# Will this change to a Trainium2 kernel pass its check?

The kernel runs 3 model parts in a row (gemma1b, dsv2, olmo1) on the 8 cores of one Trainium2 chip. It is written with Tile and Bass and kept as a source tree under src/, which a build step joins into one file. The check builds it, runs it in the instruction-level simulator with the race detector on, and compares the outputs with a reference. The source before the change passes.

## The change

~~~diff
--- a/src/schedule.py
+++ b/src/schedule.py
@@ -42,8 +42,8 @@
     t = setup.place(nc, env.arena)
     with tc.manual_schedule():
         gemma_attention(env, g, d, t)
-        gemma_ffn(env, g, d)
-        dsv2_attention(env, d, g, o)
+        gemma_ffn(env, g, d, t)
+        dsv2_attention(env, d, g, o, t)
         dsv2_out(env, d, g, o)
         dsv2_ffn(env, d, o)
         tail(env, g, d, o, outs)
@@ -70,7 +70,6 @@
         stream.batch(*wo)
         lifts = g_layer.lift_loads(env, g)
         stream.run([load] for load in lifts[:2])
-        setup.load_rest(nc, env.ins, env.c, t)
         g_scores.run(env, g)
         g_mix.run(env, g)
         r.scatter(2, g.yhead0[:])
@@ -80,24 +79,25 @@
         stream.batch(lifts[2])
         r.gather(4, g.h20[:])
         r.gather(5, g.h21[:])
-        setup.fill_rest(nc, env.lanes, env.arena, env.c, t)
-def gemma_ffn(env, g, d):
+def gemma_ffn(env, g, d, t):
     stream = env.stream
     stream.gate(ahead=True)
     stream.run(g_layer.lower_loads(env, g))
     more = d_layer.attention_loads(env, d)
+    setup.load_rest(env.nc, env.ins, env.c, t)
     stream.batch(more["w_kv"])
     stream.batch(more["w_q"])
     d_ffn.prepare(env, d)
     g_ffn.first(env, g)
-def dsv2_attention(env, d, g, o):
+def dsv2_attention(env, d, g, o, t):
     nc, tc, stream = env.nc, env.tc, env.stream
     lifts = d_layer.lift_loads(env, d)
     with Round(tc, [g.sumsa0[:], g.sumsa1[:], d.hall0[:], d.hall1[:], d.latall[:]]) as r:
         r.scatter(0, g.parta0[:])
         r.scatter(1, g.parta1[:])
         d_layer.pack(env, d)
-        g_ffn.lift_piece(env, g, 0, 4)
+        g_ffn.lift_piece(env, g, 0, 3)
+        setup.fill_rest(nc, env.lanes, env.arena, env.c, t)
         nc.scalar.preload_act_table_set(LOG_EXP)
         g_fold.run(env, g, second=False)
         stream.gate()
@@ -109,7 +109,7 @@
         d_latent.run(env, d)
         r.gather(4, d.lat[:])
         nc.scalar.preload_act_table_set(GELU)
-        g_ffn.lift_piece(env, g, 4, 7)
+        g_ffn.lift_piece(env, g, 3, 7)
         d_keys.pack(env, d)
         d_queries.run(env, d)
         stream.gate()
~~~

## Review

The diff moves setup.load_rest from the Gemma attention round into gemma_ffn and setup.fill_rest into the DeepSeek round, and it cuts lift_piece at 3 where it was 4. Where are load_rest, fill_rest and lift_piece defined and called in src/?

~~~text
$ grep -rnE 'load_rest|fill_rest|lift_piece|setup\.' src
src/gemma1b/ffn.py:28:def lift_piece(env, m, first, last):
src/schedule.py:42:    t = setup.place(nc, env.arena)
src/schedule.py:53:    setup.load_first(nc, env.ins, env.c, t)
src/schedule.py:56:    setup.load_own(nc, env.ins, env.c, t, pid)
src/schedule.py:61:        setup.fill_norm(nc, env.lanes, env.arena, env.c, t)
src/schedule.py:64:        setup.fill_first(nc, env.lanes, env.arena, env.c, t)
src/schedule.py:67:        setup.mask(nc, env.lanes, env.c, t)
src/schedule.py:73:        setup.load_rest(nc, env.ins, env.c, t)
src/schedule.py:83:        setup.fill_rest(nc, env.lanes, env.arena, env.c, t)
src/schedule.py:100:        g_ffn.lift_piece(env, g, 0, 4)
src/schedule.py:112:        g_ffn.lift_piece(env, g, 4, 7)
src/schedule.py:139:    d_ffn.lift_piece(env, d, 0, 1)
src/schedule.py:147:        d_ffn.lift_piece(env, d, 1, 3)
src/schedule.py:164:            d_ffn.lift_piece(env, d, tile, tile + 1)
src/common/setup.py:40:def load_rest(nc, ins, c, t):
src/common/setup.py:58:    with lanes.section("setup.norm", [c.ident, c.gain, t.grow0, bank]) as s:
src/common/setup.py:83:    with lanes.section("setup.mask", [c.mask1, c.pos, t.key1, t.late]) as s:
src/common/setup.py:92:def fill_rest(nc, lanes, arena, c, t):
src/dsv2/ffn.py:48:def lift_piece(env, m, first, last):
~~~

The grep placed load_rest at src/common/setup.py line 40, fill_rest at line 92 and the Gemma lift_piece at src/gemma1b/ffn.py line 28. Which tiles does load_rest write, and where are they placed?

~~~text
$ cat -n src/common/setup.py | sed -n '1,80p'
1	import numpy as np
2	from concourse import bass, mybir
3	from src.common.arena import BF16, F32, WEIGHT, half
4	from src.common.consts import ALU, FAR, GAINS, LATER, LOG_EXP, ROWS
5	from src.common import tables
6	I32 = mybir.dt.int32
7	AT = WEIGHT + 138496
8	TEMPS = {
9	    "grow": (AT, [128, 128], BF16),
10	    "grow0": (AT + 11520, [128, 128], BF16),
11	    "key1": (AT + 256, [128, 8, 48], I32),
12	    "late": (AT + 8448, [128, 2, 384], F32),
13	    "own": (AT + 3328, [128, 2, 128], BF16),
14	    "query": (AT + 7424, [128, 2, 2, 128], BF16),
15	    "turns": (AT + 3840, [128, 256], F32),
16	    "grow2": (AT + 4864, [128, 128], BF16),
17	    "key2": (AT + 5120, [128, 8, 32], I32),
18	    "cs2": (AT + 6144, [128, 2, 2, 32], BF16),
19	    "cs2r": (AT + 6400, [128, 2, 2, 4, 32], BF16),
20	}
21	def place(nc, arena):
22	    t = arena.lay("setup", TEMPS)
23	    t.tables = nc.inline_tensor(np.concatenate([tables.identity(), tables.quarter_turn(32), tables.quarter_turn(64)], axis=1), "tables32")
24	    t.where = nc.inline_tensor(tables.positions(), "positions32")
25	    return t
26	def load_first(nc, ins, c, t):
27	    nc.scalar.preload_act_table_set(LOG_EXP)
28	    nc.scalar.dma_start(t.grow0[:9, :], ins["gemma1b_g_a"].rearrange("(r d) -> r d", d=128))
29	    for name, (first, rows, _, _) in GAINS.items():
30	        if 0 < first < LATER:
31	            nc.scalar.dma_start(t.grow[first - 9 : first - 9 + rows, :], ins[name].rearrange("(r d) -> r d", d=128))
32	def load_own(nc, ins, c, t, pid):
33	    for i, name in enumerate(("cos", "sin")):
34	        mine = ins["gemma1b_" + name].rearrange("(j c) d -> c j d", c=8)[bass.ds(pid, 1), :, :]
35	        nc.sync.dma_start(t.own[:48, i, :], mine.rearrange("o j d -> (o j) d"))
36	        tiles = ins["gemma1b_" + name].rearrange("(s k p) d -> s p k d", s=2, p=96)
37	        nc.sync.dma_start(t.query[:96, i, :, :], tiles[bass.ds(pid % 2, 1), :, :, :].rearrange("o p k d -> (o p) k d"))
38	    nc.sync.dma_start(c.pos[:, 2:6], t.where[:, bass.ds(pid * 4 + 2, 4)])
39	    nc.gpsimd.iota(t.key1[:], [[1, 8], [8, 48]], base=0, channel_multiplier=0)
40	def load_rest(nc, ins, c, t):
41	    nc.sync.dma_start(t.turns[:], t.tables[:, 128:384])
42	    nc.sync.dma_start(c.pos[:, 0:2], t.where[:, 0:2])
43	    for name, (first, rows, _, _) in GAINS.items():
44	        if first >= LATER:
45	            at = first - LATER
46	            nc.sync.dma_start(t.grow2[at : at + rows, :], ins[name].rearrange("(r d) -> r d", d=128))
47	    for row, name in ((92 - LATER, "olmo1_cos"), (93 - LATER, "olmo1_sin")):
48	        twice = ins[name][:, :].unsqueeze(1).to_broadcast([1, 2, 64])
49	        nc.sync.dma_start(t.grow2[row : row + 1, :].rearrange("p (r d) -> p r d", r=2), twice)
50	    for i, name in enumerate(("cos", "sin")):
51	        nc.sync.dma_start(t.cs2[:, i, :, :], ins["dsv2_" + name].rearrange("(q p) d -> p q d", p=128))
52	def gains(nc, dve, c, got, first, last):
53	    for at, count, added, factor in [*GAINS.values(), (92, 2, 0.0, 1.0)]:
54	        if first <= at < last:
55	            dve.up(nc.vector.tensor_scalar(c.gain[:, at : at + count], got[:, at - first : at - first + count], added, factor, ALU.add, ALU.mult))
56	def fill_norm(nc, lanes, arena, c, t):
57	    bank = arena.banks[1]
58	    with lanes.section("setup.norm", [c.ident, c.gain, t.grow0, bank]) as s:
59	        rows = s.pe.up(nc.tensor.transpose(half(bank)[:, 0:9], t.grow0[:9, :], c.ident[:9, :9]))
60	        nc.vector.wait_ge(s.pe.sem, rows)
61	        gains(nc, s.dve, c, half(bank), 0, 9)
62	def fill_first(nc, lanes, arena, c, t):
63	    b = arena.banks
64	    uses = [c.ident, c.gain, c.cos1, c.sin1, c.cosq, c.sinq, t.grow, t.own, t.query, b[0], b[2]]
65	    with lanes.section("setup", uses) as s:
66	        pe, act, dve = s.pe, s.act, s.dve
67	        count = LATER - 9
68	        rows = pe.up(nc.tensor.transpose(half(b[0])[:, 0:count], t.grow[:count, :], c.ident[:count, :count]))
69	        for i in range(2):
70	            last = nc.tensor.transpose(half(b[2])[:, 64 * i : 64 * i + 48], t.own[:48, i, :], c.ident[:48, :48])
71	            for k in range(2):
72	                at = 128 + 192 * i + 96 * k
73	                last = nc.tensor.transpose(half(b[2])[:, at : at + 96], t.query[:96, i, k, :], c.ident[:96, :96])
74	        own = pe.up(last)
75	        nc.scalar.wait_ge(pe.sem, own)
76	        nc.scalar.copy(c.cos1[:], half(b[2])[:, 0:48])
77	        nc.scalar.copy(c.sin1[:], half(b[2])[:, 64:112])
78	        nc.scalar.copy(c.cosq[:], half(b[2])[:, 128:320])
79	        act.up(nc.scalar.copy(c.sinq[:], half(b[2])[:, 320:512]))
80	        nc.vector.wait_ge(pe.sem, rows)
~~~

Lines 7 to 20 place the setup temporaries from WEIGHT plus 138496 on, and load_rest (40 to 51) writes t.turns, c.pos, t.grow2 and t.cs2 on the sync queue. What do lines 81 on show of fill_rest's uses list, banks, engines and outputs?

~~~text
$ cat -n src/common/setup.py | sed -n '81,140p'
81	        gains(nc, dve, c, half(b[0]), 9, LATER)
82	def mask(nc, lanes, c, t):
83	    with lanes.section("setup.mask", [c.mask1, c.pos, t.key1, t.late]) as s:
84	        dve = s.dve
85	        key = t.key1[:].rearrange("p c j -> p (c j)")
86	        for g in range(2):
87	            late = dve.up(nc.vector.tensor_scalar(t.late[:, g, :], key, c.pos[:, 2 + 2 * g : 3 + 2 * g], None, ALU.is_gt))
88	            nc.vector.wait_ge(dve.sem, late)
89	            out = dve.up(nc.vector.scalar_tensor_tensor(t.late[:, g, :], key, c.pos[:, 3 + 2 * g : 4 + 2 * g], t.late[:, g, :], ALU.is_le, ALU.add))
90	            nc.vector.wait_ge(dve.sem, out)
91	            dve.up(nc.vector.tensor_scalar(c.mask1[:, g, :], t.late[:, g, :], FAR, None, ALU.mult))
92	def fill_rest(nc, lanes, arena, c, t):
93	    b = arena.banks
94	    uses = [c.ident, c.ones32, c.turn32, c.turn64, c.gain, c.mask2, c.cos2, c.sin2, c.pos, t.turns, t.grow2, t.key2, t.cs2, t.cs2r, b[1], b[3]]
95	    with lanes.section("setup2", uses) as s:
96	        pe, act, dve, pool = s.pe, s.act, s.dve, s.pool
97	        keys = pool.up(nc.gpsimd.iota(t.key2[:], [[1, 8], [8, 32]], base=0, channel_multiplier=0))
98	        nc.vector.memset(c.ones32[:], 1.0)
99	        for i in range(2):
100	            wide = dve.up(nc.vector.tensor_copy(t.cs2r[:, i, :, :, :], t.cs2[:, i, :, :].unsqueeze(2).to_broadcast([128, 2, 4, 32])))
101	        dve.up(nc.vector.tensor_copy(c.turn32[:], t.turns[:, 0:128]))
102	        dve.up(nc.vector.tensor_copy(c.turn64[:], t.turns[:, 128:256]))
103	        more = ROWS - LATER
104	        rows = pe.up(nc.tensor.transpose(half(b[1])[:, 0:more], t.grow2[:more, :], c.ident[:more, :more]))
105	        nc.tensor.wait_ge(dve.sem, wide)
106	        for i in range(2):
107	            for q in range(2):
108	                last = nc.tensor.transpose(half(b[3])[:, 256 * i + 128 * q : 256 * i + 128 * q + 128], t.cs2r[:, i, q, :, :].rearrange("p r d -> p (r d)"), c.ident[:, :])
109	        second = pe.up(last)
110	        nc.scalar.wait_ge(pe.sem, second)
111	        nc.scalar.copy(c.cos2[:], half(b[3])[:, 0:256])
112	        act.up(nc.scalar.copy(c.sin2[:], half(b[3])[:, 256:512]))
113	        nc.vector.wait_ge(pe.sem, rows)
114	        gains(nc, dve, c, half(b[1]), LATER, ROWS)
115	        nc.vector.wait_ge(pool.sem, keys)
116	        for q in range(2):
117	            dve.up(nc.vector.tensor_scalar(c.mask2[:, q, :], t.key2[:].rearrange("p c j -> p (c j)"), c.pos[:, q : q + 1], FAR, ALU.is_gt, ALU.mult))
~~~

The diff shows the hunks of src/schedule.py only in part, and what runs between the old and new places decides the lifetimes. Which calls stand between lines 38 and 117 around the moved load_rest and fill_rest, and which streams gate there?

~~~text
$ cat -n src/schedule.py | sed -n '38,117p'
38	    env = Env(tc, ins, stack)
39	    g = env.arena.lay("gemma", g_plan.TABLE)
40	    d = env.arena.lay("dsv2", d_plan.TABLE)
41	    o = env.arena.lay("olmo", o_plan.TABLE)
42	    t = setup.place(nc, env.arena)
43	    with tc.manual_schedule():
44	        gemma_attention(env, g, d, t)
45	        gemma_ffn(env, g, d)
46	        dsv2_attention(env, d, g, o)
47	        dsv2_out(env, d, g, o)
48	        dsv2_ffn(env, d, o)
49	        tail(env, g, d, o, outs)
50	def gemma_attention(env, g, d, t):
51	    nc, tc, stream = env.nc, env.tc, env.stream
52	    nc.sync.dma_start(env.c.ident32[:], t.tables[:, 0:128])
53	    setup.load_first(nc, env.ins, env.c, t)
54	    pid = nc.sync.partition_id()
55	    g_entry.load(nc, env.ins, g, pid)
56	    setup.load_own(nc, env.ins, env.c, t, pid)
57	    *first, wo = g_layer.attention_loads(env, g)
58	    stream.run(first)
59	    with Round(tc, [g.hq[:], g.kvall[:], g.ysums0[:], g.ysums1[:], g.hall0[:], g.hall1[:]]) as r:
60	        g_entry.root(env, g)
61	        setup.fill_norm(nc, env.lanes, env.arena, env.c, t)
62	        g_entry.run(env, g)
63	        r.scatter(0, g.hmine[:])
64	        setup.fill_first(nc, env.lanes, env.arena, env.c, t)
65	        g_keys.run(env, g)
66	        r.gather(1, g.kvo[:])
67	        setup.mask(nc, env.lanes, env.c, t)
68	        g_queries.run(env, g)
69	        stream.gate()
70	        stream.batch(*wo)
71	        lifts = g_layer.lift_loads(env, g)
72	        stream.run([load] for load in lifts[:2])
73	        setup.load_rest(nc, env.ins, env.c, t)
74	        g_scores.run(env, g)
75	        g_mix.run(env, g)
76	        r.scatter(2, g.yhead0[:])
77	        r.scatter(3, g.yhead1[:])
78	        g_attn_out.run(env, g)
79	        stream.gate()
80	        stream.batch(lifts[2])
81	        r.gather(4, g.h20[:])
82	        r.gather(5, g.h21[:])
83	        setup.fill_rest(nc, env.lanes, env.arena, env.c, t)
84	def gemma_ffn(env, g, d):
85	    stream = env.stream
86	    stream.gate(ahead=True)
87	    stream.run(g_layer.lower_loads(env, g))
88	    more = d_layer.attention_loads(env, d)
89	    stream.batch(more["w_kv"])
90	    stream.batch(more["w_q"])
91	    d_ffn.prepare(env, d)
92	    g_ffn.first(env, g)
93	def dsv2_attention(env, d, g, o):
94	    nc, tc, stream = env.nc, env.tc, env.stream
95	    lifts = d_layer.lift_loads(env, d)
96	    with Round(tc, [g.sumsa0[:], g.sumsa1[:], d.hall0[:], d.hall1[:], d.latall[:]]) as r:
97	        r.scatter(0, g.parta0[:])
98	        r.scatter(1, g.parta1[:])
99	        d_layer.pack(env, d)
100	        g_ffn.lift_piece(env, g, 0, 4)
101	        nc.scalar.preload_act_table_set(LOG_EXP)
102	        g_fold.run(env, g, second=False)
103	        stream.gate()
104	        more = d_layer.attention_loads(env, d)
105	        stream.batch(more["w_lift"], *more["w_o"])
106	        d_entry.run(env, d)
107	        r.gather(2, d.h0[:])
108	        r.gather(3, d.h1[:])
109	        d_latent.run(env, d)
110	        r.gather(4, d.lat[:])
111	        nc.scalar.preload_act_table_set(GELU)
112	        g_ffn.lift_piece(env, g, 4, 7)
113	        d_keys.pack(env, d)
114	        d_queries.run(env, d)
115	        stream.gate()
116	        stream.batch(*lifts)
117	        d_keys.run(env, d)
~~~

fill_rest (lines 92 to 117) writes c.ones32, c.turn32, c.turn64 and c.mask2 directly, c.gain through bank 1, and c.cos2 and c.sin2 through bank 3. Its new place follows d_ffn.prepare, g_ffn.first and d_layer.pack. Hazard one: who in src/ reads these outputs before line 100, and where does WEIGHT (hazard two, shared bytes) appear?

~~~text
$ grep -rnE '\bc\.(ones32|turn32|turn64|gain|mask2|cos2|sin2|pos)\b|LATER|WEIGHT' src
src/olmo1/plan.py:1:from src.common.arena import BF16, F32, WEIGHT as W, WORK as A
src/olmo1/token.py:5:    uses = [m.hall, m.wq, m.wk, m.wv, m.qk, m.turned, m.qr, m.vt, m.prod, c.turn64, c.gain, c.ones32, *b[:4]]
src/olmo1/token.py:20:        swapped = pe.up(nc.tensor.matmul(b[2][:, : 2 * PAIRS], c.turn64[:, :], m.qk[:, :], start=True, stop=True))
src/olmo1/token.py:24:        t = dve.up(nc.vector.tensor_scalar(m.turned[:], b[2][:, : 2 * PAIRS], c.gain[:, 93:94], None, ALU.mult))
src/olmo1/token.py:27:        t = dve.up(nc.vector.scalar_tensor_tensor(m.qr[:], b[0][:, : 2 * PAIRS], c.gain[:, 92:93], m.turned[:], ALU.mult, ALU.add))
src/olmo1/token.py:31:        pe.up(nc.tensor.matmul(b[3][:PAIRS, 0:1], m.prod[:, :], c.ones32[:, :], start=True, stop=True))
src/olmo1/entry.py:6:    uses = [x, m.mean, m.cen, m.cg, m.sq, m.rs, m.h, c.ones, c.gain, c.eps, b[6], b[7]]
src/gemma1b/queries.py:6:    uses = [m.hq, m.wq, m.qprod, m.qraw, m.qsq, m.qrs, m.qt, c.ones, c.gain, c.eps, c.cosq, c.sinq, b[5], b[6], b[7]]
src/gemma1b/plan.py:1:from src.common.arena import BF16, F32, WEIGHT as W, WORK as A
src/gemma1b/fold.py:9:    uses = [*(sums for _, _, sums in parts), m.fold, m.fsq, m.rs, m.x1, c.y0t, c.ident, c.ones, c.gain, c.eps, b[7], b[6]]
src/gemma1b/attn_out.py:6:    uses = [m.ysums0, m.ysums1, c.ident, m.sq, m.xg, m.rs, m.t, m.xt, m.x1, m.h20, m.h21, c.ones, c.gain, c.eps, b[6], b[7], b[5]]
src/gemma1b/entry.py:30:    with lanes.section("gemma.entry", [m.xt, m.xg, m.rs, m.hmine, c.gain]) as s:
src/gemma1b/keys.py:6:    uses = [m.hmine, m.wk, m.wv, m.kprod, m.kraw, m.ksq, m.krs, m.kvo, c.ones, c.gain, c.eps, c.cos1, c.sin1, *b[:4]]
src/common/arena.py:4:CONST, WORK, WEIGHT, END = 0, 7936, 62016, 212800
src/common/setup.py:3:from src.common.arena import BF16, F32, WEIGHT, half
src/common/setup.py:4:from src.common.consts import ALU, FAR, GAINS, LATER, LOG_EXP, ROWS
src/common/setup.py:7:AT = WEIGHT + 138496
src/common/setup.py:30:        if 0 < first < LATER:
src/common/setup.py:38:    nc.sync.dma_start(c.pos[:, 2:6], t.where[:, bass.ds(pid * 4 + 2, 4)])
src/common/setup.py:42:    nc.sync.dma_start(c.pos[:, 0:2], t.where[:, 0:2])
src/common/setup.py:44:        if first >= LATER:
src/common/setup.py:45:            at = first - LATER
src/common/setup.py:47:    for row, name in ((92 - LATER, "olmo1_cos"), (93 - LATER, "olmo1_sin")):
src/common/setup.py:55:            dve.up(nc.vector.tensor_scalar(c.gain[:, at : at + count], got[:, at - first : at - first + count], added, factor, ALU.add, ALU.mult))
src/common/setup.py:58:    with lanes.section("setup.norm", [c.ident, c.gain, t.grow0, bank]) as s:
src/common/setup.py:64:    uses = [c.ident, c.gain, c.cos1, c.sin1, c.cosq, c.sinq, t.grow, t.own, t.query, b[0], b[2]]
src/common/setup.py:67:        count = LATER - 9
src/common/setup.py:81:        gains(nc, dve, c, half(b[0]), 9, LATER)
src/common/setup.py:83:    with lanes.section("setup.mask", [c.mask1, c.pos, t.key1, t.late]) as s:
src/common/setup.py:87:            late = dve.up(nc.vector.tensor_scalar(t.late[:, g, :], key, c.pos[:, 2 + 2 * g : 3 + 2 * g], None, ALU.is_gt))
src/common/setup.py:89:            out = dve.up(nc.vector.scalar_tensor_tensor(t.late[:, g, :], key, c.pos[:, 3 + 2 * g : 4 + 2 * g], t.late[:, g, :], ALU.is_le, ALU.add))
src/common/setup.py:94:    uses = [c.ident, c.ones32, c.turn32, c.turn64, c.gain, c.mask2, c.cos2, c.sin2, c.pos, t.turns, t.grow2, t.key2, t.cs2, t.cs2r, b[1], b[3]]
src/common/setup.py:98:        nc.vector.memset(c.ones32[:], 1.0)
src/common/setup.py:101:        dve.up(nc.vector.tensor_copy(c.turn32[:], t.turns[:, 0:128]))
src/common/setup.py:102:        dve.up(nc.vector.tensor_copy(c.turn64[:], t.turns[:, 128:256]))
src/common/setup.py:103:        more = ROWS - LATER
src/common/setup.py:111:        nc.scalar.copy(c.cos2[:], half(b[3])[:, 0:256])
src/common/setup.py:112:        act.up(nc.scalar.copy(c.sin2[:], half(b[3])[:, 256:512]))
src/common/setup.py:114:        gains(nc, dve, c, half(b[1]), LATER, ROWS)
src/common/setup.py:117:            dve.up(nc.vector.tensor_scalar(c.mask2[:, q, :], t.key2[:].rearrange("p c j -> p (c j)"), c.pos[:, q : q + 1], FAR, ALU.is_gt, ALU.mult))
(56 lines in all)
~~~

Up to its cut at 40 of 56 lines, the grep showed WEIGHT is 62016 and END 212800 (src/common/arena.py line 4) and plans import WEIGHT as W; src/dsv2 readers were not shown. The tiles t.turns to t.cs2r of load_rest and fill_rest lie from W+142336 to W+145920. Which DeepSeek tiles does src/dsv2/plan.py place there?

~~~text
$ cat -n src/dsv2/plan.py | sed -n '1,80p'
1	from src.common.arena import BF16, F32, WEIGHT as W, WORK as A
2	TABLE = {
3	    "wkv": (W + 69312, [128, 16, 576], BF16),
4	    "wq": (W + 87744, [128, 16, 384], BF16),
5	    "wqr": (W + 100032, [128, 16, 128], BF16),
6	    "lift": (W + 104128, [128, 4, 512], BF16),
7	    "wo": (W + 108224, [128, 2, 2048], BF16),
8	    "gate": (W + 116416, [128, 11040], BF16),
9	    "up": (W, [128, 11040], BF16),
10	    "down": (W + 22080, [128, 6, 2048], BF16),
11	    "wkr": (A + 25152, [128, 16, 128], BF16),
12	    "hall0": (W + 138496, [128, 8, 8, 32], BF16),
13	    "hall1": (W + 142592, [128, 8, 8, 32], BF16),
14	    "xg": (A + 13280, [128, 16, 32], F32),
15	    "sq": (A + 15328, [128, 16, 32], BF16),
16	    "lv": (A + 13280, [128, 4, 256], BF16),
17	    "h0": (A + 16352, [128, 8, 32], BF16),
18	    "h1": (A + 16864, [128, 8, 32], BF16),
19	    "rs": (A + 17376, [128, 32], F32),
20	    "lat": (A + 17504, [128, 5, 32], BF16),
21	    "latg": (A + 17824, [128, 4, 32], F32),
22	    "lsq": (A + 18336, [128, 4, 32], BF16),
23	    "lrs": (A + 18592, [128, 32], F32),
24	    "mix": (A + 18720, [128, 2, 256], BF16),
25	    "latall": (A + 29920, [128, 8, 5, 32], BF16),
26	    "q": (A + 32480, [128, 3, 256], BF16),
27	    "kn": (A + 34016, [128, 2, 256], BF16),
28	    "kr": (A + 35040, [128, 2, 256], BF16),
29	    "v": (A + 36064, [128, 2, 256], BF16),
30	    "t": (A + 47008, [128, 2, 256], F32),
31	    "sm": (W + 146688, [128, 4, 256], F32),
32	    "st": (A + 53888, [128, 16], F32),
33	    "p": (W + 138496, [128, 4, 256], BF16),
34	    "inv": (W + 140544, [128, 2, 256], F32),
35	    "pt": (W + 144640, [128, 2, 2, 256], BF16),
36	    "part0": (A + 37088, [128, 8, 8, 32], BF16),
37	    "part1": (A + 41184, [128, 8, 8, 32], BF16),
38	    "sums0": (A + 22848, [128, 8, 8, 32], BF16),
39	    "sums1": (A + 26944, [128, 8, 8, 32], BF16),
40	    "x1": (A + 32480, [128, 16, 32], F32),
41	    "hall20": (A + 3328, [128, 8, 8, 32], BF16),
42	    "hall21": (A + 7424, [128, 8, 8, 32], BF16),
43	    "ha0": (A + 17504, [128, 8, 48], BF16),
44	    "ha1": (A + 18272, [128, 8, 48], BF16),
45	    "hb": (A + 37088, [128, 16, 208], BF16),
46	    "act": (A + 34560, [128, 3, 208], F32),
47	    "hida": (A + 19744, [128, 6, 48], BF16),
48	    "hidb": (A, [128, 6, 208], BF16),
49	    "parta": (A + 23232, [128, 8, 16, 6], BF16),
50	    "sumsa": (A + 24768, [128, 8, 16, 6], BF16),
51	    "partb0": (A + 37920, [128, 8, 8, 26], BF16),
52	    "partb1": (A + 41248, [128, 8, 8, 26], BF16),
53	    "sumsb0": (A + 44576, [128, 8, 8, 26], BF16),
54	    "sumsb1": (A + 47904, [128, 8, 8, 26], BF16),
55	    "y1t": (A + 51232, [128, 16, 32], BF16),
56	    "nat0": (A + 23232, [128, 1024], BF16),
57	    "nat1": (A + 20736, [128, 1024], BF16),
58	}
~~~

src/gemma1b/plan.py line 1 also imports WEIGHT as W, so Gemma tiles can lie over t.turns, t.grow2, t.key2, t.cs2 and t.cs2r at W+142336 to W+145920. Which Gemma tiles does src/gemma1b/plan.py place there?

~~~text
$ cat -n src/gemma1b/plan.py | sed -n '1,80p'
1	from src.common.arena import BF16, F32, WEIGHT as W, WORK as A
2	TABLE = {
3	    "wk": (W, [128, 9, 256], BF16),
4	    "wv": (W + 4608, [128, 9, 256], BF16),
5	    "wq": (W + 9216, [128, 9, 256], BF16),
6	    "wo": (W + 13824, [128, 2, 1152], BF16),
7	    "gate": (W + 22080, [128, 9, 864], BF16),
8	    "up": (W + 37632, [128, 9, 864], BF16),
9	    "down": (W + 53184, [128, 7, 1152], BF16),
10	    "xo": (A, [128, 1152], BF16),
11	    "xt": (A + 2304, [128, 9, 48], F32),
12	    "sq": (A + 4032, [128, 9, 48], BF16),
13	    "xg": (A + 4896, [128, 9, 48], F32),
14	    "rs": (A + 49600, [128, 48], F32),
15	    "kprod": (A + 6624, [128, 4, 48], F32),
16	    "ksq": (A + 7392, [128, 2, 48], BF16),
17	    "krs": (A + 7584, [128, 48], F32),
18	    "kvo": (A + 7776, [128, 4, 48], BF16),
19	    "kvall": (A + 8160, [128, 8, 4, 48], BF16),
20	    "hmine": (A + 11232, [128, 8, 9, 24], BF16),
21	    "hq": (A + 39712, [128, 8, 9, 24], BF16),
22	    "vt": (A + 47008, [128, 2, 384], BF16),
23	    "v": (A + 43168, [128, 3, 256], BF16),
24	    "qprod": (A + 15168, [128, 4, 192], F32),
25	    "qsq": (A + 18240, [128, 2, 192], BF16),
26	    "qrs": (A + 19008, [128, 192], F32),
27	    "qt": (A + 19776, [128, 2, 192], BF16),
28	    "sm": (A + 20544, [128, 2, 384], F32),
29	    "p": (A + 23616, [128, 2, 384], BF16),
30	    "inv": (A + 25152, [128, 192], F32),
31	    "qraw": (A + 25920, [128, 2, 192], F32),
32	    "kraw": (A + 27456, [128, 2, 48], F32),
33	    "pt": (A + 28224, [128, 3, 192], BF16),
34	    "st": (A + 29376, [128, 16], F32),
35	    "mix": (A + 29440, [128, 2, 192], BF16),
36	    "yhead0": (A + 15168, [128, 8, 5, 24], BF16),
37	    "yhead1": (A + 17088, [128, 8, 4, 24], BF16),
38	    "ysums0": (A + 49792, [128, 8, 5, 24], BF16),
39	    "ysums1": (A + 51712, [128, 8, 4, 24], BF16),
40	    "t": (A + 30208, [128, 9, 48], F32),
41	    "h20": (A + 31936, [128, 5, 48], BF16),
42	    "h21": (A + 32416, [128, 4, 48], BF16),
43	    "x1": (A + 45280, [128, 9, 48], F32),
44	    "hall0": (A + 32800, [128, 8, 5, 48], BF16),
45	    "hall1": (A + 36640, [128, 8, 4, 48], BF16),
46	    "act": (A, [128, 3, 256], F32),
47	    "hida": (A + 3072, [128, 7, 256], BF16),
48	    "hidb": (A + 52096, [128, 7, 128], BF16),
49	    "parta0": (A + 6912, [128, 8, 5, 32], BF16),
50	    "parta1": (A + 9472, [128, 8, 4, 32], BF16),
51	    "partb": (A, [128, 8, 9, 16], BF16),
52	    "sumsa0": (A + 20544, [128, 8, 5, 32], BF16),
53	    "sumsa1": (A + 23104, [128, 8, 4, 32], BF16),
54	    "sumsb": (A + 49792, [128, 8, 9, 16], BF16),
55	    "fold": (A + 11520, [128, 9, 32], F32),
56	    "fsq": (A + 12672, [128, 9, 32], BF16),
57	    "nat": (A + 26304, [128, 1152], BF16),
58	}
~~~

Worked from the plans: d.hall0 spans W+138496 to W+142592 and d.hall1 W+142592 to W+146688, so t.turns straddles both and t.grow2, t.key2, t.cs2 and t.cs2r lie inside d.hall1; the Gemma table has nothing there. Line 96 opens Round with both halls before fill_rest. Where is Round defined, and scatter, gather, section, gate?

~~~text
$ grep -rnE 'class |def (scatter|gather|section|gate|batch|run|lay|__enter__|__exit__|send|_.*)\(' src/common
src/common/arena.py:5:class Arena:
src/common/arena.py:6:    def __init__(self, nc, stack):
src/common/arena.py:12:    def lay(self, prefix, table):
src/common/stream.py:1:class Stream:
src/common/stream.py:3:    def __init__(self, tc):
src/common/stream.py:10:    def gate(self, ahead=False):
src/common/stream.py:12:    def batch(self, *loads):
src/common/stream.py:22:    def run(self, batches):
src/common/order.py:2:class Line:
src/common/order.py:3:    def __init__(self, sem):
src/common/order.py:9:class Section:
src/common/order.py:10:    def __init__(self, tc, name, sems, uses):
src/common/order.py:14:    def __enter__(self):
src/common/order.py:22:    def __exit__(self, *exc):
src/common/order.py:29:class Lanes:
src/common/order.py:31:    def __init__(self, tc):
src/common/order.py:34:    def section(self, name, uses):
src/common/env.py:5:class Env:
src/common/env.py:6:    def __init__(self, tc, ins, stack):
src/common/exchange.py:4:class Round:
src/common/exchange.py:5:    def __init__(self, tc, into):
src/common/exchange.py:7:    def __enter__(self):
src/common/exchange.py:11:    def __exit__(self, *exc):
src/common/exchange.py:13:    def _send(self, i, mine, **how):
src/common/exchange.py:16:    def gather(self, i, mine, pattern="R p n t -> S p R n t"):
src/common/exchange.py:18:    def scatter(self, i, mine, pattern="R p S n t -> S p R n t"):
src/common/exchange.py:32:def _route(arm, rank):
~~~

The grep placed Round at src/common/exchange.py line 4 with __enter__ at 7 and _send at 13, and the sections at src/common/order.py. At Round's opening, what is reserved for the receiving tiles, and can a peer's gather land in d.hall0 or d.hall1 while this core still runs fill_rest?

~~~text
$ cat -n src/common/exchange.py | sed -n '1,50p'
1	from concourse import mybir
2	from concourse.libnrt import get_dma_mask_from_physical, logical_to_physical_core_id, PhysicalAddress
3	CHIP = [list(range(8))]
4	class Round:
5	    def __init__(self, tc, into):
6	        self.tc, self.into = tc, into
7	    def __enter__(self):
8	        self.ctx = self.tc.collective(replica_groups=CHIP, shared_outs=self.into, sems=len(self.into))
9	        self.cc = self.ctx.__enter__()
10	        return self
11	    def __exit__(self, *exc):
12	        return self.ctx.__exit__(*exc)
13	    def _send(self, i, mine, **how):
14	        count = self.cc.remote_dma_broadcast_einops(self.into[i], mine, remote_sem=self.cc.sems[i], **how)
15	        self.cc.wait_inc(self.cc.sems[i], count, acquire=[self.into[i]])
16	    def gather(self, i, mine, pattern="R p n t -> S p R n t"):
17	        self._send(i, mine, repeat=pattern)
18	    def scatter(self, i, mine, pattern="R p S n t -> S p R n t"):
19	        self._send(i, mine, rearrange=pattern)
20	    def to_rank0(self, i, mine, place):
21	        tc, cc, every = self.tc, self.cc, self.into[i]
22	        tc.nc.sync.dma_start(place(0), mine)
23	        for arm in tc.SwitchCoreId(engines=[mybir.EngineType.Pool], n=128):
24	            rank = arm.logical % 8
25	            if rank:
26	                pid, rid, mask = _route(arm, 0)
27	                cc.remote_dma(place(rank), mine, remote_sem=cc.sems[i], pid=pid, routing_id=rid, dma_engine_mask=mask)
28	            else:
29	                phys = [logical_to_physical_core_id(arm.logical + r, arm.node_id_4) for r in range(8)]
30	                total = sum(get_dma_mask_from_physical(p, phys[0]).bit_count() for p in phys[1:])
31	                cc.wait_inc(cc.sems[i], total, acquire=[every])
32	def _route(arm, rank):
33	    phys = logical_to_physical_core_id(arm.logical - arm.logical % 8 + rank, arm.node_id_4)
34	    to = PhysicalAddress.from_phys(phys, node_id=arm.node_id_4)
35	    return to.pnc, to.rid, get_dma_mask_from_physical(int(arm) % 128, phys)
36	def on_rank0(tc, body):
37	    for arm in tc.SwitchCoreId(engines=[mybir.EngineType.SP], n=128):
38	        if arm.logical % 8 == 0:
39	            body()
~~~

fill_rest enters through lanes.section with a uses list, and src/common/order.py line 9 holds Section and line 29 Lanes. What does a section do with its uses on entry and exit, and on which engines and semaphores?

~~~text
$ cat -n src/common/order.py | sed -n '1,50p'
1	ENGINES = ("pe", "act", "dve", "pool")
2	class Line:
3	    def __init__(self, sem):
4	        self.sem, self.n = sem, 0
5	    def up(self, ins):
6	        ins.then_inc(self.sem, 1)
7	        self.n += 1
8	        return self.n
9	class Section:
10	    def __init__(self, tc, name, sems, uses):
11	        self.tc, self.name, self.uses, self.done = tc, name, list(uses), {}
12	        self.lines = {e: Line(sems[e]) for e in ENGINES}
13	        self.early = set()
14	    def __enter__(self):
15	        self.pe, self.act, self.dve, self.pool = (self.lines[e] for e in ENGINES)
16	        self.ctx = self.tc.tile_critical(name=self.name, done=self.done)
17	        self.ctx.__enter__()
18	        return self
19	    def free(self, line, count, *tensors):
20	        self.done.setdefault((line.sem, count), []).extend(t[:] for t in tensors)
21	        self.early |= {id(t) for t in tensors}
22	    def __exit__(self, *exc):
23	        if exc[0] is None:
24	            last = [t[:] for t in self.uses if id(t) not in self.early]
25	            for line in self.lines.values():
26	                if line.n:
27	                    self.done.setdefault((line.sem, line.n), []).extend(last)
28	        return self.ctx.__exit__(*exc)
29	class Lanes:
30	    RING = 4
31	    def __init__(self, tc):
32	        self.tc, self.turn = tc, 0
33	        self.sets = [{e: tc.alloc_semaphore(f"lane_{e}{i}") for e in ENGINES} for i in range(self.RING)]
34	    def section(self, name, uses):
35	        sems = self.sets[self.turn % self.RING]
36	        self.turn += 1
37	        return Section(self.tc, name, sems, uses)
~~~

Round.__enter__ hands shared_outs=self.into to tc.collective, and line 15 names the tile in acquire= of its own wait_inc; Section posts its uses as done per lane semaphore (lines 22 to 28). What decides is when lib frees shared_outs to peers: where in lib/concourse is shared_outs handled?

~~~text
$ grep -rnE shared_outs lib/concourse
(library or docs, not printed)
~~~

The grep pointed to lib/concourse/tile.py: a shared_outs parameter at 2329 and the combined list shared_aps at 2429. A hazard still open is d.hall0 and d.hall1 over t.turns to t.cs2r. At entry, do lines 2429 on wait for earlier local uses, and do they order fill_rest, which follows the entry, against peers' writes?

~~~text
$ cat -n lib/concourse/tile.py | sed -n '2429,2508p'
(library or docs, not printed)
~~~

Lines 2482 to 2487 of lib/concourse/tile.py answer half: at step 0 the gpsimd barrier signal carries the shared buffers as its release (unless siblings are used), so it likely waits for earlier local uses. They show no wait of a peer for uses after entry. Still open: d_layer.pack, banks 1 and 3, and the unseen src/dsv2 readers. Does the detector report d.hall0 or d.hall1 against the setup tiles?

## Verdict

1. The change moves load_rest into gemma_ffn and fill_rest behind scatters 0 and 1 and g_ffn.lift_piece(0, 3), inside the Round opened at src/schedule.py line 96.
2. Memory: AT is W+138496 (src/common/setup.py line 7). t.turns spans AT+3840 to AT+4864; t.grow2, t.key2, t.cs2 and t.cs2r follow to AT+7424, that is W+142336 to W+145920. src/dsv2/plan.py lines 12 and 13 put d.hall0 at W+138496 to W+142592 and d.hall1 at W+142592 to W+146688. The tiles overlap.
3. Before, fill_rest (line 83) preceded that Round. Its entry signal releases the shared buffers (lib/concourse/tile.py lines 2482 to 2487), likely after earlier local uses, so peers wrote later.
4. Now fill_rest writes t.key2 and t.cs2r and reads t.turns, t.grow2 and t.cs2 after that release. A peer reaches gather 2 and 3 (lines 107 and 108) after scatters, g_fold and d_entry; this core's scatters precede its fill_rest. No line read makes the peer wait for fill_rest. The acquire at src/common/exchange.py line 15 is on the receiver and cannot hold the sender.
5. Open: whether d_layer.pack reads the setup constants, and who holds banks 1 and 3; src/dsv2 readers were cut from the grep. A build refusal is also possible but weighs less.
6. The overlap weighs most: remote writes and local accesses are unordered, likely a data race.

Forecast: data race.

## The check

~~~text
tile_stack_gemma1b_dsv2_olmo1.py: 49 modules, 1642 lines
E   concourse.bass_interp.WorkerRaceCondition: Worker process crashed during simulation: 1 (exit code 1), 2 (exit code 1), 3 (exit code 1), 4 (exit code 1), 5 (exit code 1), 6 (exit code 1), 7 (exit code 1), 8 (exit code 1)
E   Worker 1 raised bass_rust.RaceCondition: Multi-core race on timed_kernel/dsv2_hall1_177: prior op issued by core 0, current op issued by core 4 (detected on core 0)
E   WRITE(timed_kernel/dsv2_hall1_177) without proper synchronization with prior op READ(timed_kernel/setup_cs2_266) which is core 0 DVE instruction #76, but this WRITE is only synchronized with core 0 DVE instructions through #71.
E   Prior Instruction I-1103 : DVE TensorCopy wait:S[DMAHW5_88]>=48 out=[dt.bfloat16@timed_kernel/setup_cs2r_267_set:[[512, 128], [1, 256]]] in=[dt.bfloat16@timed_kernel/setup_cs2_266_set:[[128, 128], [32, 2], [0, 4], [1, 32]]]  update:S[lane_dve1]++1 layer=timed_kernel
E   Current Instruction I-1218 :  PL RemoteDMABroadcastHostgenTriggerAnt wait:S[DMAHOSTGEN0_88]>=48 out=[dt.bfloat16@timed_kernel/dsv2_hall1_177_set:[[2048, 128], [1, 2048]]] in=[dt.bfloat16@timed_kernel/dsv2_h1_182_set:[[256, 128], [1, 256]]] contiguous_bytes=512 remote_sem=127 remote_sem_name=collective_1_88 local_sem_update=SyncUpdate(sync_type='semaphore', id=148, ant_name='DMAHOSTGEN3_88', update_mode='sem-add-imm', update_value=16, update_reg=None) src_stride_d=0 src_stride_i=262144 src_stride_j=0 dst_stride_s=512 dst_stride_i=262144 dst_stride_j=0 dim_i=128 dim_j=1 dst_shared=False cce=0 cce_dtype=0 replica_group_size=8 port_peer_only=False  layer=timed_kernel
E   Prior READ AP: PhysicalAccessPattern(ap=[[128, 128], [32, 2], [0, 4], [1, 32]], offset=0, dtype=dt.bfloat16, dynamic_ap_info=None, memref='timed_kernel/setup_cs2_266', memsetref='timed_kernel/setup_cs2_266_set', shape_register=None, bass_ap=None)
E   Current WRITE AP: PhysicalAccessPattern(ap=[[2048, 128], [1, 256]], offset=1024, dtype=dt.bfloat16, dynamic_ap_info=None, memref='timed_kernel/dsv2_hall1_177', memsetref='timed_kernel/dsv2_hall1_177_set', shape_register=None, bass_ap=None)
E   Shadow view of prior READ:683
E   Shadow view of current WRITE:927
E   Prior Instruction Traceback:
E     File "test_sim_stack_gemma1b_dsv2_olmo1.py", line 1161, in test_tile_stack_gemma1b_dsv2_olmo1
E       _rtest()
E     File "test_sim_stack_gemma1b_dsv2_olmo1.py", line 867, in test_tile_stack_gemma1b_dsv2_olmo1
E       _ret = tile_stack_gemma1b_dsv2_olmo1_kernel(tc, ins, outs)
E     File "src/main.py:17, in tile_stack_gemma1b_dsv2_olmo1_kernel
E       schedule__run(tc, {name: ap for name, ap in ins.items()}, outs, stack)
E     File "src/schedule.py:46, in schedule__run
E       schedule__dsv2_attention(env, d, g, o, t)
E     File "src/schedule.py:100, in schedule__dsv2_attention
E       common_setup__fill_rest(nc, env.lanes, env.arena, env.c, t)
E     File "src/common/setup.py:100, in common_setup__fill_rest
E       wide = dve.up(nc.vector.tensor_copy(t.cs2r[:, i, :, :, :], t.cs2[:, i, :, :].unsqueeze(2).to_broadcast([128, 2, 4, 32])))
E   Current Instruction Traceback:
E     File "test_sim_stack_gemma1b_dsv2_olmo1.py", line 1161, in test_tile_stack_gemma1b_dsv2_olmo1
E       _rtest()
E     File "test_sim_stack_gemma1b_dsv2_olmo1.py", line 867, in test_tile_stack_gemma1b_dsv2_olmo1
E       _ret = tile_stack_gemma1b_dsv2_olmo1_kernel(tc, ins, outs)
E     File "src/main.py:17, in tile_stack_gemma1b_dsv2_olmo1_kernel
E       schedule__run(tc, {name: ap for name, ap in ins.items()}, outs, stack)
E     File "src/schedule.py:46, in schedule__run
E       schedule__dsv2_attention(env, d, g, o, t)
E     File "src/schedule.py:108, in schedule__dsv2_attention
E       r.gather(3, d.h1[:])
E     File "src/common/exchange.py:17, in gather
E       self._send(i, mine, repeat=pattern)
E     File "src/common/exchange.py:14, in _send
E       count = self.cc.remote_dma_broadcast_einops(self.into[i], mine, remote_sem=self.cc.sems[i], **how)
E     File "concourse/tile.py", line 989, in remote_dma_broadcast_einops
E     File "concourse/bass.py", line 830, in remote_dma_broadcast_einops
E   (The other workers' errors are in this exception's `raised`, and on stderr.)
1 failed
~~~

## Finding the cause

The detector names d.hall1 and t.cs2: a gather 3 write by core 4 reaches core 0 unordered after fill_rest's read (setup.py line 100), as forecast. One way out is other bytes for the setup tiles; src/dsv2/plan.py line 31 shows d.sm at W+146688 with 4096 bytes. Which tiles of src/olmo1/plan.py, still unread, lie near there?

~~~text
$ grep -rnE 'W( \+ [0-9]+)?, \[' src/olmo1/plan.py
4:    "v": (W + 46656, [128, 96, 128], BF16),
5:    "wq": (W + 95808, [128, 16, 256], BF16),
6:    "wk": (W + 104000, [128, 16, 256], BF16),
7:    "wv": (W + 138496, [128, 16, 256], BF16),
8:    "wo0": (W + 112192, [128, 8, 256], BF16),
9:    "wo1": (W + 146688, [128, 8, 256], BF16),
~~~

d.sm at W+146688 to W+150784 is the candidate place for the setup tiles of load_rest and fill_rest, over the bytes of t.late (setup.mask) and t.grow0 (setup.fill_norm). Where in src/dsv2 is m.sm written or read, and where do c.ones32, c.turn32, c.gain, c.cos2, c.sin2 and c.mask2 have readers?

~~~text
$ grep -rnE 'm\.sm\b|d\.sm\b|c\.(ones32|turn32|turn64|gain|mask2|cos2|sin2|pos)\b' src/dsv2
src/dsv2/latent.py:6:    uses = [m.h0, m.h1, m.wkv, m.wkr, m.lat, m.latg, m.lsq, m.lrs, c.ones, c.gain, c.eps, b[5], b[6]]
src/dsv2/queries.py:5:    with lanes.section("dsv2.queries", [m.hall0, m.hall1, m.wq, m.wqr, m.q, m.t, c.turn32, c.cos2, c.sin2, *b[:4]]) as s:
src/dsv2/queries.py:24:                swapped = pe.up(nc.tensor.matmul(b[3][:, :256], c.turn32[:, :], m.q[:, 2, :], start=True, stop=True))
src/dsv2/queries.py:26:                dve.up(nc.vector.tensor_tensor(wide(m.t[:, 0, :]), wide(m.q[:, 2, :]), order(c.cos2[:]), ALU.mult))
src/dsv2/queries.py:28:                t = dve.up(nc.vector.tensor_tensor(wide(m.t[:, 1, :]), wide(b[3][:, :256]), order(c.sin2[:]), ALU.mult))
src/dsv2/scores.py:5:    with lanes.section("dsv2.scores", [m.q, m.kn, m.kr, m.sm, m.p, m.pt, m.st, c.mask2, c.ident, *b[:6]]) as s:
src/dsv2/scores.py:12:            groups.append((b[i][:, :256], c.mask2[:, i % 2, :], m.sm[:, i, :], m.p[:, i, :], m.st[:, 2 * i : 2 * i + 2], full))
src/dsv2/attn_out.py:6:    uses = [m.sums0, m.sums1, m.x1, m.sq, m.xg, m.rs, m.h0, m.h1, c.y0t, c.ident, c.ones, c.gain, c.eps, b[6], b[7]]
src/dsv2/entry.py:6:    with lanes.section("dsv2.entry", [c.y0t, m.sq, m.xg, m.rs, m.h0, m.h1, c.ones, c.gain, c.eps, b[7]]) as s:
src/dsv2/keys.py:8:    with lanes.section("dsv2.keys", [m.latall, m.lv, m.lift, m.kn, m.kr, m.v, m.t, c.turn32, c.cos2, c.sin2, *b[3:8]]) as s:
src/dsv2/keys.py:12:        swapped = pe.up(nc.tensor.matmul(b[3][:, :256], c.turn32[:, :], raw, start=True, stop=True))
src/dsv2/keys.py:27:        dve.up(nc.vector.tensor_tensor(wide(m.t[:, 0, :]), raw, order(c.cos2[:]), ALU.mult))
src/dsv2/keys.py:29:        t = dve.up(nc.vector.tensor_tensor(wide(m.t[:, 1, :]), wide(b[3][:, :256]), order(c.sin2[:]), ALU.mult))
~~~

src/common/arena.py line 12 holds lay, which places each table's tiles at fixed addresses; whether tiles of different names at the same bytes are ordered by Tile decides whether t.turns to t.cs2r may lie over t.late and d.sm. What does lay hand to the allocator for such tiles?

~~~text
$ cat -n src/common/arena.py | sed -n '1,40p'
1	from types import SimpleNamespace
2	from concourse import mybir
3	BF16, F32 = mybir.dt.bfloat16, mybir.dt.float32
4	CONST, WORK, WEIGHT, END = 0, 7936, 62016, 212800
5	class Arena:
6	    def __init__(self, nc, stack):
7	        self.nc = nc
8	        self.base = -(-nc.sbuf_base // 64) * 64
9	        self.slab = stack.enter_context(nc.sbuf_tensor("arena", [128, END // 4], F32, align_bytes=64))
10	        assert nc.sbuf_base - self.base >= END, (nc.sbuf_base, self.base)
11	        self.banks = [stack.enter_context(nc.psum_tensor(f"bank{i}", [128, 512], F32)) for i in range(8)]
12	    def lay(self, prefix, table):
13	        out = {}
14	        for name, (at, shape, dtype) in table.items():
15	            size = 2 if dtype == BF16 else 4
16	            for n in shape[1:]:
17	                size *= n
18	            assert at % 32 == 0 and at + size <= END, (prefix, name, at, size)
19	            out[name] = self.nc.alloc_sbuf_tensor_at(f"{prefix}_{name}", shape, dtype, offset=self.base + at)
20	        return SimpleNamespace(**out)
21	def half(bank):
22	    return bank[:, :].bitcast(BF16)
~~~

lay fixes each tile at base plus its offset without an exclusion, and the greps put m.sm in src/dsv2 only in scores.py and olmo wo1 over the same bytes. Next to settle is the changed cut: does lift_piece at 0 to 3 and 3 to 7 hold banks 1 or 3 or m.act across the place where fill_rest now stands?

~~~text
$ cat -n src/gemma1b/ffn.py | sed -n '1,75p'
1	from src.common import ffn
2	from src.common.consts import ACT
3	from src.gemma1b.config import FIRST, HIDDEN_TILES, OWN, SPLIT, TILES
4	TILES_ROWS = [(i, rows) for i, (_, rows) in enumerate(HIDDEN_TILES)]
5	AT = [at for at, _ in HIDDEN_TILES]
6	ROWS = [rows for _, rows in HIDDEN_TILES]
7	def _lift(nc, s, m, banks, tiles, hid, a, z, split=0, tick=None):
8	    return ffn.lift(
9	        nc, s, banks, tiles, TILES,
10	        lambda i, k: m.gate[:, k, AT[i] : AT[i] + ROWS[i]],
11	        lambda i, k: m.up[:, k, AT[i] : AT[i] + ROWS[i]],
12	        lambda k: m.hall0[:, :, k, a:z] if k < SPLIT else m.hall1[:, :, k - SPLIT, a:z],
13	        ACT.Gelu_apprx_tanh, lambda i: m.act[:, i, :], lambda i: hid[: ROWS[i], i, :], 8 * (z - a), split, tick,
14	    )
15	def _lower(nc, s, m, banks, outs, hid, out, ready, columns, halves=None):
16	    ffn.lower(
17	        nc, s, banks, outs, len(ROWS),
18	        lambda n, k: m.down[: ROWS[k], k, 128 * n : 128 * n + 128],
19	        lambda k: hid[: ROWS[k], k, :], ready,
20	        out, columns, lambda bank: bank.rearrange("p (c t) -> p c t", c=8), halves,
21	    )
22	def first(env, m):
23	    nc, b = env.nc, env.banks
24	    with env.lanes.section("gemma.ffn", [m.hall0, m.hall1, m.gate, m.up, m.down, m.act, m.hida, m.parta0, m.parta1, *b[:7]]) as s:
25	        ready = _lift(nc, s, m, b[0:6], TILES_ROWS, m.hida, 0, FIRST, SPLIT, env.stream.tick)
26	        out = ffn.in_halves(SPLIT, m.parta0, m.parta1)
27	        _lower(nc, s, m, b[3:7], range(TILES), m.hida, out, ready, 8 * FIRST, (SPLIT, m.parta0, m.parta1))
28	def lift_piece(env, m, first, last):
29	    nc, lanes, b = env.nc, env.lanes, env.banks
30	    with lanes.section("gemma.lift", [m.hall0, m.hall1, m.gate, m.up, m.act, m.hidb, *b[: min(3, last - first)]]) as s:
31	        _lift(nc, s, m, b[0:3], TILES_ROWS[first:last], m.hidb, FIRST, OWN)
32	def lower_piece(env, m, first, last):
33	    nc, lanes, b = env.nc, env.lanes, env.banks
34	    with lanes.section("gemma.lower", [m.hidb, m.down, m.partb, *b[3 : 3 + min(3, last - first)]]) as s:
35	        _lower(nc, s, m, b[3:6], range(first, last), m.hidb, lambda n: m.partb[:, :, n, :], (), 8 * (OWN - FIRST))
~~~

src/olmo1/plan.py puts wo1 at W+146688, the bytes proposed for t.turns to t.cs2r, and schedule.py after line 117 is unprinted. Are the olmo loads and the DeepSeek scores placed after fill_rest at line 100, and do other Rounds take shared tiles there?

~~~text
$ cat -n src/schedule.py | sed -n '82,160p'
82	def gemma_ffn(env, g, d, t):
83	    stream = env.stream
84	    stream.gate(ahead=True)
85	    stream.run(g_layer.lower_loads(env, g))
86	    more = d_layer.attention_loads(env, d)
87	    setup.load_rest(env.nc, env.ins, env.c, t)
88	    stream.batch(more["w_kv"])
89	    stream.batch(more["w_q"])
90	    d_ffn.prepare(env, d)
91	    g_ffn.first(env, g)
92	def dsv2_attention(env, d, g, o, t):
93	    nc, tc, stream = env.nc, env.tc, env.stream
94	    lifts = d_layer.lift_loads(env, d)
95	    with Round(tc, [g.sumsa0[:], g.sumsa1[:], d.hall0[:], d.hall1[:], d.latall[:]]) as r:
96	        r.scatter(0, g.parta0[:])
97	        r.scatter(1, g.parta1[:])
98	        d_layer.pack(env, d)
99	        g_ffn.lift_piece(env, g, 0, 3)
100	        setup.fill_rest(nc, env.lanes, env.arena, env.c, t)
101	        nc.scalar.preload_act_table_set(LOG_EXP)
102	        g_fold.run(env, g, second=False)
103	        stream.gate()
104	        more = d_layer.attention_loads(env, d)
105	        stream.batch(more["w_lift"], *more["w_o"])
106	        d_entry.run(env, d)
107	        r.gather(2, d.h0[:])
108	        r.gather(3, d.h1[:])
109	        d_latent.run(env, d)
110	        r.gather(4, d.lat[:])
111	        nc.scalar.preload_act_table_set(GELU)
112	        g_ffn.lift_piece(env, g, 3, 7)
113	        d_keys.pack(env, d)
114	        d_queries.run(env, d)
115	        stream.gate()
116	        stream.batch(*lifts)
117	        d_keys.run(env, d)
118	    nc.scalar.preload_act_table_set(LOG_EXP)
119	    d_scores.run(env, d)
120	    d_mix.run(env, d)
121	def dsv2_out(env, d, g, o):
122	    with Round(env.tc, [d.sums0[:], d.sums1[:], d.hall20[:], d.hall21[:], g.sumsb[:]]) as r:
123	        r.scatter(0, d.part0[:])
124	        r.scatter(1, d.part1[:])
125	        g_ffn.lower_piece(env, g, 0, 9)
126	        r.scatter(4, g.partb[:])
127	        d_attn_out.run(env, d)
128	        d_ffn.prepare_lower(env, d)
129	        r.gather(2, d.h0[:])
130	        r.gather(3, d.h1[:])
131	        g_fold.run(env, g, second=True)
132	def dsv2_ffn(env, d, o):
133	    d_ffn.pack(env, d)
134	    d_ffn.lift(env, d)
135	    env.stream.gate()
136	    env.stream.batch(*d_layer.lower_loads(env, d))
137	    env.stream.batch(*o_layer.loads(env, o)["k"])
138	    d_ffn.pack_more(env, d)
139	    d_ffn.lift_piece(env, d, 0, 1)
140	    d_ffn.lower(env, d)
141	def tail(env, g, d, o, outs):
142	    nc, tc, stream = env.nc, env.tc, env.stream
143	    y0, y1, y2 = g_output.buffer(env), d_output.buffers(env), o_output.buffer(env)
144	    into = [d.sumsa[:], o.hall[:], o.mixall[:], d.sumsb0[:], d.sumsb1[:], o.res[:], y0[:], y1[0][:], y1[1][:], y2[:]]
145	    with Round(tc, into) as r:
146	        r.scatter(0, d.parta[:])
147	        d_ffn.lift_piece(env, d, 1, 3)
148	        nc.scalar.preload_act_table_set(LOG_EXP)
149	        g_output.rows(env, g)
150	        d_fold.first(env, d)
151	        stream.gate()
152	        more = o_layer.loads(env, o)
153	        stream.batch(*more["qkv"])
154	        stream.batch(*more["v"])
155	        stream.batch(*more["wo"])
156	        o_entry.run(env, o, d.y1t)
157	        r.gather(1, o.h[:])
158	        r.scatter(5, d.y1t[:, :, 0:6].rearrange("p (s n) t -> p s n t", s=8))
159	        r.to_rank0(6, g.nat[:48, :], g_output.place(y0))
160	        on_rank0(tc, lambda: nc.sync.dma_start(outs[0][:, :], y0[:, :]))
~~~

schedule.py's stream.gate and stream.batch calls order the weight loads, and load_rest follows lower_loads on the sync queue. Which queue and dependency does src/common/stream.py use, so that moving the setup tiles could block or reorder a load?

~~~text
$ cat -n src/common/stream.py | sed -n '1,50p'
1	class Stream:
2	    DEPTH = 8
3	    def __init__(self, tc):
4	        self.tc, self.turn = tc, 0
5	        self.sems = [tc.alloc_semaphore(f"stream{i}") for i in range(self.DEPTH)]
6	        self.pace, self.ticks, self.need = tc.alloc_semaphore("pace"), 0, 0
7	    def tick(self):
8	        self.tc.nc.tensor.nop().then_inc(self.pace, 1)
9	        self.ticks += 1
10	    def gate(self, ahead=False):
11	        self.need = self.ticks + ahead
12	    def batch(self, *loads):
13	        sem = self.sems[self.turn % self.DEPTH]
14	        tensors = list({id(load[0]): load[0] for load in loads}.values())
15	        with self.tc.tile_critical(name=f"load{self.turn}", done={(sem, 16 * len(loads)): [t[:] for t in tensors]}):
16	            if self.need:
17	                self.tc.nc.sync.wait_ge(self.pace, self.need)
18	                self.need = 0
19	            for tensor, source, *dst in loads:
20	                self.tc.nc.sync.dma_start(dst[0] if dst else tensor[:], source).then_inc(sem, 16)
21	        self.turn += 1
22	    def run(self, batches):
23	        for loads in batches:
24	            self.batch(*loads)
25	def pieces(tensor, source, cuts, dst=None):
26	    dst = tensor[:] if dst is None else dst
27	    edges = [0, *cuts, source.shape[1]]
28	    return [(tensor, source[:, a:z, :], dst[:, a:z, :]) for a, z in zip(edges, edges[1:])]
~~~

Lines 119, 155 and 96 to 117 of src/schedule.py show d_scores and the olmo wo loads after fill_rest; gate sets only the next batch's pace wait; lift_piece uses banks 0 to 2 and lists m.act. Does ffn.lift, which src/gemma1b/ffn.py takes from src/common, index banks and m.act by slot so that 3 to 7 is sound?

~~~text
$ cat -n src/common/ffn.py | sed -n '1,60p'
1	from src.common.consts import ALU
2	def lift(nc, s, banks, tiles, depth, gate, up, moving, act_fn, act, hidden, columns, split=0, tick=None):
3	    pe, sc, dve = s.pe, s.act, s.dve
4	    ring, counts, fulls = 3 if split else len(banks), [], {}
5	    def products(bank, at, w, m, ks):
6	        for k in ks:
7	            last = nc.tensor.matmul(bank[: w(m, k).shape[-1], at : at + columns], w(m, k), moving(k), start=k == 0, stop=k == depth - 1)
8	        return last
9	    if split:
10	        for ks in (range(split), range(split, depth)):
11	            for i, (m, _) in enumerate(tiles[:ring]):
12	                products(banks[2 * i], 0, gate, m, ks)
13	                last = products(banks[2 * i + 1], 0, up, m, ks)
14	                if ks[-1] == depth - 1:
15	                    fulls[i] = pe.up(last)
16	                elif i == 0 and tick:
17	                    tick()
18	    for i, (m, rows) in enumerate(tiles):
19	        wide = split and i < ring
20	        bank, second = (banks[2 * i], banks[2 * i + 1]) if wide else (banks[i % ring],) * 2
21	        at = 0 if wide else 256
22	        if not wide:
23	            if i >= ring:
24	                nc.tensor.wait_ge(dve.sem, counts[i - ring])
25	            products(bank, 0, gate, m, range(depth))
26	            fulls[i] = pe.up(products(bank, 256, up, m, range(depth)))
27	        nc.scalar.wait_ge(pe.sem, fulls[i])
28	        if i >= ring:
29	            nc.scalar.wait_ge(dve.sem, counts[i - ring])
30	        lit = sc.up(nc.scalar.activation(act(i % ring)[:rows, :columns], bank[:rows, :columns], act_fn))
31	        nc.vector.wait_ge(sc.sem, lit)
32	        counts.append(dve.up(nc.vector.tensor_tensor(hidden(m), act(i % ring)[:rows, :columns], second[:rows, at : at + columns], ALU.mult)))
33	    return counts
34	def lower(nc, s, banks, outs, depth, down, hidden, ready, out, columns, view, halves=None):
35	    pe, sc, dve = s.pe, s.act, s.dve
36	    ring, freed = len(banks), []
37	    for i, n in enumerate(outs):
38	        bank = banks[i % ring]
39	        if i >= ring:
40	            line, count = freed[i - ring]
41	            nc.tensor.wait_ge(line.sem, count)
42	        for k in range(depth):
43	            if i == 0 and ready:
44	                nc.tensor.wait_ge(dve.sem, ready[min(max(k, 2), len(ready) - 1)])
45	            last = nc.tensor.matmul(bank[:, :columns], down(n, k), hidden(k), start=k == 0, stop=k == depth - 1)
46	        full = pe.up(last)
47	        if i % 2:
48	            nc.vector.wait_ge(pe.sem, full)
49	            freed.append((dve, dve.up(nc.vector.tensor_copy(out(n), view(bank[:, :columns])))))
50	        else:
51	            nc.scalar.wait_ge(pe.sem, full)
52	            freed.append((sc, sc.up(nc.scalar.copy(out(n), view(bank[:, :columns])))))
53	        if halves and n == halves[0] - 1:
54	            s.free(sc, sc.n, halves[1])
55	            s.free(dve, dve.n, halves[1])
56	def in_halves(split, first, second):
57	    return lambda n: first[:, :, n, :] if n < split else second[:, :, n - split, :]
58	def fold(nc, pe, ident, into, parts, tick=None):
59	    for r in range(8):
60	        last = nc.tensor.matmul(into, ident[:, :], parts(r), start=r == 0, stop=r == 7)
~~~

Beyond the read tables, tiles could be placed at fixed bytes of the arena by other files, such as the output buffers of schedule.py line 143. Which lines of src/ place memory, that is call lay or alloc_sbuf_tensor_at or sbuf_tensor, or name END, so that W+146688 to W+150272 has a complete list of owners?

~~~text
$ grep -rnE '\.lay\(|alloc_sbuf|sbuf_tensor|\bEND\b|t\.late|t\.grow0|\.slab' src
src/schedule.py:39:    g = env.arena.lay("gemma", g_plan.TABLE)
src/schedule.py:40:    d = env.arena.lay("dsv2", d_plan.TABLE)
src/schedule.py:41:    o = env.arena.lay("olmo", o_plan.TABLE)
src/common/arena.py:4:CONST, WORK, WEIGHT, END = 0, 7936, 62016, 212800
src/common/arena.py:9:        self.slab = stack.enter_context(nc.sbuf_tensor("arena", [128, END // 4], F32, align_bytes=64))
src/common/arena.py:10:        assert nc.sbuf_base - self.base >= END, (nc.sbuf_base, self.base)
src/common/arena.py:18:            assert at % 32 == 0 and at + size <= END, (prefix, name, at, size)
src/common/arena.py:19:            out[name] = self.nc.alloc_sbuf_tensor_at(f"{prefix}_{name}", shape, dtype, offset=self.base + at)
src/common/setup.py:22:    t = arena.lay("setup", TEMPS)
src/common/setup.py:28:    nc.scalar.dma_start(t.grow0[:9, :], ins["gemma1b_g_a"].rearrange("(r d) -> r d", d=128))
src/common/setup.py:58:    with lanes.section("setup.norm", [c.ident, c.gain, t.grow0, bank]) as s:
src/common/setup.py:59:        rows = s.pe.up(nc.tensor.transpose(half(bank)[:, 0:9], t.grow0[:9, :], c.ident[:9, :9]))
src/common/setup.py:83:    with lanes.section("setup.mask", [c.mask1, c.pos, t.key1, t.late]) as s:
src/common/setup.py:87:            late = dve.up(nc.vector.tensor_scalar(t.late[:, g, :], key, c.pos[:, 2 + 2 * g : 3 + 2 * g], None, ALU.is_gt))
src/common/setup.py:89:            out = dve.up(nc.vector.scalar_tensor_tensor(t.late[:, g, :], key, c.pos[:, 3 + 2 * g : 4 + 2 * g], t.late[:, g, :], ALU.is_le, ALU.add))
src/common/setup.py:91:            dve.up(nc.vector.tensor_scalar(c.mask1[:, g, :], t.late[:, g, :], FAR, None, ALU.mult))
src/common/env.py:11:        self.c = self.arena.lay("const", consts.TABLE)
~~~

ffn.lift indexes act and its banks by slot (i % ring, lines 20 to 32), so a 3 to 7 cut is sound for them, and the list of lay calls shows the fixed-address owners: the Gemma, DeepSeek, olmo, setup and constant tables. At W+146688 to W+150272 the read tables show the end of t.query (up to W+146944), t.late, t.grow0, d.sm and olmo wo1. Does moving the five setup tiles there cure the race?

The detector finds core 4's gather 3 (src/schedule.py line 108) writing d.hall1 on core 0 without order after core 0's DVE read of t.cs2 (src/common/setup.py line 100). t.turns to t.cs2r occupy W+142336 to W+145920, inside d.hall0 and d.hall1. The Round opened at line 95 lists both halls as receiving tiles, and its entry likely releases them after the uses before it. The change put fill_rest at line 100, behind that entry and behind the scatters at lines 96 and 97, so peers can pass g_fold and d_entry and send while fill_rest still reads. Cure: place the five tiles at AT+8192 to AT+11776, W+146688 to W+150272, over d.sm, which no Round in the printed schedule lists as a receiver and which dsv2.scores uses after this Round.

~~~diff
--- a/src/common/setup.py
+++ b/src/common/setup.py
@@ -12,11 +12,11 @@
     "late": (AT + 8448, [128, 2, 384], F32),
     "own": (AT + 3328, [128, 2, 128], BF16),
     "query": (AT + 7424, [128, 2, 2, 128], BF16),
-    "turns": (AT + 3840, [128, 256], F32),
-    "grow2": (AT + 4864, [128, 128], BF16),
-    "key2": (AT + 5120, [128, 8, 32], I32),
-    "cs2": (AT + 6144, [128, 2, 2, 32], BF16),
-    "cs2r": (AT + 6400, [128, 2, 2, 4, 32], BF16),
+    "turns": (AT + 8192, [128, 256], F32),
+    "grow2": (AT + 9216, [128, 128], BF16),
+    "key2": (AT + 9472, [128, 8, 32], I32),
+    "cs2": (AT + 10496, [128, 2, 2, 32], BF16),
+    "cs2r": (AT + 10752, [128, 2, 2, 4, 32], BF16),
 }
 def place(nc, arena):
     t = arena.lay("setup", TEMPS)
~~~

The check likely passes: fill_rest no longer touches d.hall0 or d.hall1, t.late and t.grow0 are used in the first round, and d.sm and olmo wo1 come after fill_rest. The remaining risk is a further hazard that the stopped run did not reach, in a bank or a constant.

~~~text
tile_stack_gemma1b_dsv2_olmo1.py: 49 modules, 1642 lines
Relative error of output 0 in the simulator: 5.003e-03
Relative error of output 1 in the simulator: 6.582e-03
Relative error of output 2 in the simulator: 7.500e-03
1 passed
~~~

## Why

The change moved fill_rest to src/schedule.py line 100, inside the Round opened at line 95, which lists d.hall0 and d.hall1 as receiving tiles. In src/common/setup.py, t.turns, t.grow2, t.key2, t.cs2 and t.cs2r lay on bytes of those halls. The changed kernel's run raised RaceCondition on core 0: core 4's gather 3 (line 108) wrote d.hall1 without order after the DVE read of t.cs2 at setup.py line 100. With the five tiles at W+146688 to W+150272 and fill_rest still at line 100, the check passed. All five moved together, so the runs do not isolate whether the others also raced.

In these versions, fill_rest with its five tiles on bytes of d.hall0 and d.hall1 held before that Round's entry and failed inside it, while fill_rest inside held once those five lay elsewhere.

Read before the verdict: src/common/setup.py:1-80, src/common/setup.py:81-140, src/schedule.py:38-117, src/dsv2/plan.py:1-80, src/gemma1b/plan.py:1-80, src/common/exchange.py:1-50, src/common/order.py:1-50, lib/concourse/tile.py:2429-2508.
